# Will this change to a Trainium2 kernel pass its check?

The kernel runs 3 model parts in a row (whispe, codegen350, persimmon) on the 8 cores of one Trainium2 chip. It is written with Tile and Bass and kept as a source tree under src/, which a build step joins into one file. The check builds it, runs it in the instruction-level simulator with the race detector on, and compares the outputs with a reference. The source before the change passes.

## The change

~~~diff
--- a/src/codegen350/down.py
+++ b/src/codegen350/down.py
@@ -7,5 +7,5 @@
     pairs = [(k["c.mix"], k["c.wo"])] + [(k["c.hid"][:, m, :], k["c.wdn"][:, m, :]) for m in range(4)]
     for n, j in enumerate(tiles):
         down_tile(k, "c_down", banks[n], pairs, j, part[:, j, :])
-        send_partial(k, k["e.got1"][:, 1024 * j : 1024 * (j + 1)], part[:, j, :])
+        send_partial(k, k["e.got"][:, 1024 * j : 1024 * (j + 1)], part[:, j, :])
 
--- a/src/codegen350/hand_over.py
+++ b/src/codegen350/hand_over.py
@@ -5,7 +5,7 @@
     row(k, "c.bdn", k.ins["codegen350_b_down"])
 def total(k, rows, tiles, bank):
     k.live[f"c.total{rows.start}"] = ps = k.banks.f32("c_sum", bank, 2)
-    reduce_rows(k, ps[rows], [(j, partial(k, "e.got1", 1024 * j, 1024)) for j in tiles], rows, "c.bdn", (k["w.y"],))
+    reduce_rows(k, ps[rows], [(j, partial(k, "e.got", 1024 * j, 1024)) for j in tiles], rows, "c.bdn", (k["w.y"],))
 def store(k, rows):
     k.nc.scalar.copy(out=k["c.y"][rows, :], in_=k[f"c.total{rows.start}"][rows].rearrange("p a b -> p (a b)"))
 def to_rank0(k, rows, tiles):
--- a/src/codegen350/plan.py
+++ b/src/codegen350/plan.py
@@ -17,8 +17,8 @@
     Buffer("c.sin", (128, 512), BF16, "start", "c.qkv"),
 ]
 WORK = [
-    Buffer("c.angle", (128, 2, 4, 16), BF16, "start", "w.attend"),
-    Buffer("c.wide", (128, 2, 4, 128), BF16, "start", "w.attend"),
+    Buffer("c.angle", (128, 2, 4, 16), BF16, "w.attend", "w.out"),
+    Buffer("c.wide", (128, 2, 4, 128), BF16, "w.attend", "w.out"),
     Buffer("c.z", (64, 1024), BF16, "c.norm", "c.norm"),
     Buffer("c.hl", (128, 8, 64), BF16, "c.norm", "c.attend"),
     Buffer("c.raw", (128, 3, 512), BF16, "c.qkv", "c.qkv"),
--- a/src/common/kit.py
+++ b/src/common/kit.py
@@ -15,6 +15,10 @@
     def take(self, name):
         self.live[name] = self.arena.take(name)
         return self.live[name]
+    def take_rows(self, name, used):
+        tile = self.take(name)
+        self.nc.gpsimd.memset(tile[used:, :], 0.0)
+        return tile
     def __getitem__(self, name):
         return self.live[name]
     def local_rows(self, tile, source, tiles):
--- a/src/common/landing.py
+++ b/src/common/landing.py
@@ -4,8 +4,7 @@
     Buffer("e.mix", (128, 768), BF16, "start", "end"),
     Buffer("e.h0", (128, 4096), BF16, "start", "end"),
     Buffer("e.h1", (128, 2048), BF16, "start", "end"),
-    Buffer("e.got0", (128, 6144), BF16, "start", "end"),
-    Buffer("e.got1", (128, 4096), BF16, "start", "end"),
+    Buffer("e.got", (128, 6144), BF16, "start", "end"),
 ]
 BOXES = {"e.rows0": (8, 96, 1024), "e.rows1": (8, 64, 1024), "e.rows2": (8, 32, 2048)}
 SENDS = 28
--- a/src/common/stream.py
+++ b/src/common/stream.py
@@ -1,4 +1,5 @@
 from dataclasses import dataclass
+RING = 12
 @dataclass(frozen=True)
 class Load:
     buffer: str
@@ -6,13 +7,16 @@
     source: object
 class Stream:
     def __init__(self, kit):
-        self.kit = kit
+        self.kit, self.count = kit, 0
+        self.sems = [kit.tc.alloc_semaphore(f"stream{i}") for i in range(RING)]
     def run(self, loads):
         k = self.kit
         for one in loads:
-            if one.buffer not in k.live:
-                k.take(one.buffer)
-            k.nc.sync.dma_start(out=one.view(k[one.buffer]), in_=one.source(k.ins))
+            tile = k.live.get(one.buffer) or k.take(one.buffer)
+            sem = self.sems[self.count % RING]
+            self.count += 1
+            with k.tc.tile_critical(name=f"load_{one.buffer}", done={(sem, 16): [tile]}):
+                k.nc.sync.dma_start(out=one.view(tile), in_=one.source(k.ins)).then_inc(sem, 16)
 def blocked(name):
     return lambda ins: ins[name].rearrange("(p k) n -> p k n", k=8)
 def tall(name):
--- a/src/persimmon/config.py
+++ b/src/persimmon/config.py
@@ -3,5 +3,6 @@
 FIRST = 2
 WIDTH = 2048
 HIDDEN = 1024
+FIRST_COLUMN = 2048
 ROWS = slice(32, 64)
 
--- a/src/persimmon/down.py
+++ b/src/persimmon/down.py
@@ -1,6 +1,6 @@
 from src.common.ffn import down_tile
 from src.common.finish import send_partial
-from src.persimmon.config import TILES
+from src.persimmon.config import FIRST_COLUMN, TILES
 def run(k):
     part = k.take("p.part")
     for j in range(TILES):
@@ -9,5 +9,5 @@
             pairs = [(k["p.hid"][:, m, :], k[f"p.wdn{m // 2}"][:, m % 2, cols]) for m in range(8)]
             down_tile(k, "p_down", 4 + 2 * half if j == 0 else 2 * half, pairs, j, part[:, j, cols])
             at = 2048 * j + 1024 * half
-            send_partial(k, k["e.got0"][:, at : at + 1024], part[:, j, cols])
+            send_partial(k, k["e.got"][:, FIRST_COLUMN + at : FIRST_COLUMN + at + 1024], part[:, j, cols])
 
--- a/src/persimmon/finish.py
+++ b/src/persimmon/finish.py
@@ -1,14 +1,14 @@
 from src.common.finish import collect, reduce_rows
 from src.common.landing import partial
 from src.common.params import row
-from src.persimmon.config import FIRST, ROWS, TILES
+from src.persimmon.config import FIRST, FIRST_COLUMN, ROWS, TILES
 def load(k):
     row(k, "p.bdn", k.ins["persimmon_b_down"])
 def run(k):
     y, box = k.take("p.y"), k["e.rows2"]
     for half in range(2):
         cols, ps = slice(1024 * half, 1024 * (half + 1)), k.banks.f32("p_sum", 4 + 2 * half, 2)
-        parts = [(FIRST + i, partial(k, "e.got0", 2048 * i + 1024 * half, 1024)) for i in range(TILES)]
+        parts = [(FIRST + i, partial(k, "e.got", FIRST_COLUMN + 2048 * i + 1024 * half, 1024)) for i in range(TILES)]
         reduce_rows(k, ps[ROWS], parts, ROWS, "p.bdn", (k["c.y"],), cols.start)
         for n in range(2):
             at = slice(cols.start + 512 * n, cols.start + 512 * (n + 1))
--- a/src/persimmon/plan.py
+++ b/src/persimmon/plan.py
@@ -4,7 +4,7 @@
 SHARDS = {"persimmon_w_up": (None, AXES), "persimmon_b_up": (AXES,), "persimmon_w_down": (AXES, None)}
 WEIGHTS = [
     *(Buffer(f"p.wup{i}", (128, 4, 1024), BF16, "w.qkv", "p.up") for i in range(4)),
-    *(Buffer(f"p.wdn{i}", (128, 2, 2048), BF16, "w.up", "p.down") for i in range(4)),
+    *(Buffer(f"p.wdn{i}", (128, 2, 2048), BF16, "w.attend", "p.down") for i in range(4)),
 ]
 WORK = [
     Buffer("p.z", (64, 1024), BF16, "p.norm", "p.norm"),
--- a/src/schedule.py
+++ b/src/schedule.py
@@ -25,7 +25,7 @@
 from src.whispe import plan as w_plan
 from src.whispe import qkv as w_qkv
 STAGES = (
-    "start", "w.norm", "w.qkv", "w.attend", "w.out", "w.up", "w.down", "w.hand", "c.norm", "w.late", "c.qkv",
+    "start", "w.norm", "w.qkv", "w.values", "w.attend", "w.out", "w.up", "w.down", "w.hand", "c.norm", "w.late", "c.qkv", "w.last",
     "c.attend", "c.up", "c.down", "c.hand", "p.norm", "c.late", "p.up", "p.down", "p.finish", "end",
 )
 LEAD, TRAIL = range(4), range(4, 6)
@@ -39,19 +39,21 @@
     w_norm.load(k)
     w_qkv.load(k)
     k.stream.run(w_plan.LOADS + c_plan.LOADS)
-    for name in ("w.xl", "w.hi", "w.lo", "w.y"):
-        k.nc.gpsimd.memset(k.take(name)[w.MINE :, :], 0.0)
-    k.local_rows(k["w.xl"], k.ins["whispe_x"], w.TILES)
+    k.local_rows(k.take_rows("w.xl", w.MINE), k.ins["whispe_x"], w.TILES)
     w_attend.prepare(k)
-    for one in (w_out.load, w_up.load, w_hand.load, c_rotary.load, c_norm.load, c_up.load, c_hand.load):
+    for one in (w_out.load, w_up.load, w_hand.load, c_norm.load, c_up.load, c_hand.load):
         one(k)
     for one in (p_norm.load, p_up.load, p_finish.load):
         one(k)
     k.consts.late()
+def behind_values(k):
+    k.stream.run(p_plan.DOWN_LOADS)
+    c_rotary.load(k)
 def run(k):
     w_norm.run(k, w_qkv.Projections(k).step)
     k.stream.run(p_plan.UP_LOADS)
-    w_attend.run(k)
+    w_attend.run(k, lambda: behind_values(k))
+    w_out.prepare(k)
     w_out.project(k, w.LEAD, 2)
     warm(k, 7, 10)
     w_out.norm(k, w.LEAD)
@@ -62,10 +64,10 @@
     w_out.norm(k, w.TRAIL)
     w_out.send(k, w.TRAIL, 4, "e.h1", "w.hl1")
     w_up.run(k, w.LEAD, "e.h0", 4, 2)
-    k.stream.run(p_plan.DOWN_LOADS)
     w_down.run(k, LEAD, (0, 2, 4, 6), lambda j: j != 0 and w_down.send(k, 0 if j == 1 else j, j + 1))
     w_up.run(k, w.TRAIL, "e.h1", 0, 4, later=True)()
     k.nc.scalar.preload_act_table_set(EXP_SET)
+    k.take_rows("w.y", w.MINE)
     w_hand.total(k, w.LEAD, LEAD, 2)
     c_norm.norm(k)
     w_down.run(k, TRAIL, (4, 6), lambda j: None)
@@ -73,7 +75,7 @@
     w_down.send(k, 4, 6)
     w_hand.store(k, w.LEAD)
     c_attend.prepare(k)
-    k.nc.gpsimd.memset(k.take("c.y")[c.MINE.stop :, :], 0.0)
+    k.take_rows("c.y", c.MINE.stop)
     warm(k, 7, 16)
     c_qkv.project(k, 4)
     store_lead = c_up.run(k, c.LEAD, 0)
--- a/src/whispe/attend.py
+++ b/src/whispe/attend.py
@@ -32,12 +32,13 @@
         for h in range(2):
             a.scores(i, h)
             yield
-def run(k):
+def run(k, behind_values):
     a = k["w.att"]
     k.take("w.mix")
     for n, _ in enumerate(scores(a, 0)):
         if n:
             qkv.values(k, n - 1, 3 + n)
+    behind_values()
     a.max_row(0)
     fills = [(h, pair) for pair in range(3) for h in range(2)]
     for c in range(3):
--- a/src/whispe/ffn_down.py
+++ b/src/whispe/ffn_down.py
@@ -9,5 +9,5 @@
         then(j)
 def send(k, lo, hi):
     part = k["w.part"][:, lo:hi, :].rearrange("p a b -> p (a b)")
-    send_partial(k, k["e.got0"][:, 1024 * lo : 1024 * hi], part)
+    send_partial(k, k["e.got"][:, 1024 * lo : 1024 * hi], part)
 
--- a/src/whispe/hand_over.py
+++ b/src/whispe/hand_over.py
@@ -5,7 +5,7 @@
     row(k, "w.bdn", k.ins["whispe_b_down"])
 def total(k, rows, tiles, bank):
     k.live[f"w.total{rows.start}"] = ps = k.banks.f32("w_sum", bank, 2)
-    parts = [(j, partial(k, "e.got0", 1024 * j, 1024)) for j in tiles]
+    parts = [(j, partial(k, "e.got", 1024 * j, 1024)) for j in tiles]
     reduce_rows(k, ps[rows], parts, rows, "w.bdn", (k["w.hi"], k["w.lo"]))
 def store(k, rows):
     k.nc.scalar.copy(out=k["w.y"][rows, :], in_=k[f"w.total{rows.start}"][rows].rearrange("p a b -> p (a b)"))
--- a/src/whispe/out_proj.py
+++ b/src/whispe/out_proj.py
@@ -3,10 +3,15 @@
 from src.common.params import add_row, columns, row
 from src.common.transpose import BLOCKS, turn_rows
 from src.common.types import ALU
+from src.whispe.config import MINE
 def load(k):
     row(k, "w.bo", k.ins["whispe_b_o"])
     columns(k, "w.gm", k.ins["whispe_g_m"], BLOCKS)
     columns(k, "w.bm", k.ins["whispe_b_m"], BLOCKS)
+def prepare(k):
+    k.take("w.z")
+    for name in ("w.hi", "w.lo"):
+        k.take_rows(name, MINE)
 def project(k, rows, bank):
     nc, wo, mixg = k.nc, k["w.wo"], mixed(k, rows.start, rows.stop)
     k.live[f"w.sum{rows.start}"] = ps = k.banks.f32("w_out", bank, 2)
@@ -17,8 +22,6 @@
         for r in range(8):
             nc.tensor.matmul(out, lhsT=mixg[:, r, :], rhs=wo[:, r, cols], start=False, stop=r == 7)
 def norm(k, rows):
-    if "w.z" not in k.live:
-        k.take("w.z")
     normalize(k, k["w.z"], k[f"w.sum{rows.start}"], rows)
 def send(k, rows, bank, landing, hl):
     own, ps = k.take(hl), k[f"w.sum{rows.start}"][rows].rearrange("p a b -> p (a b)")
--- a/src/whispe/plan.py
+++ b/src/whispe/plan.py
@@ -9,7 +9,7 @@
 WEIGHTS = [
     Buffer("w.wq", (128, 8, 128), BF16, "start", "w.qkv"),
     Buffer("w.wk", (128, 8, 128), BF16, "start", "w.qkv"),
-    Buffer("w.wv", (128, 8, 128), BF16, "start", "w.attend"),
+    Buffer("w.wv", (128, 8, 128), BF16, "start", "w.values"),
     Buffer("w.wo", (128, 8, 1024), BF16, "start", "w.out"),
     Buffer("w.wup", (128, 8, 512), BF16, "start", "w.late"),
     Buffer("w.wdn", (128, 4, 1024), BF16, "start", "w.late"),
@@ -18,20 +18,20 @@
     Buffer("w.x", (128, 6, 1024), BF16, "start", "w.norm"),
     Buffer("w.xl", (128, 1024), BF16, "start", "w.out"),
     Buffer("w.junk", (128, 1024), BF16, "start", "w.norm"),
-    Buffer("w.h", (128, 8, 768), BF16, "w.norm", "w.attend"),
+    Buffer("w.h", (128, 8, 768), BF16, "w.norm", "w.values"),
     Buffer("w.q", (128, 2, 768), BF16, "start", "w.attend"),
     Buffer("w.k", (128, 2, 768), BF16, "start", "w.attend"),
     Buffer("w.v", (128, 2, 6, 128), BF16, "start", "w.attend"),
     Buffer("w.p", (128, 2, 2, 6, 256), BF16, "w.attend", "w.attend"),
     Buffer("w.mix", (128, 768), BF16, "w.attend", "w.out"),
-    Buffer("w.hi", (128, 1024), BF16, "start", "w.late"),
-    Buffer("w.lo", (128, 1024), BF16, "start", "w.late"),
+    Buffer("w.hi", (128, 1024), BF16, "w.out", "w.last"),
+    Buffer("w.lo", (128, 1024), BF16, "w.out", "w.last"),
     Buffer("w.z", (96, 1024), BF16, "w.out", "w.out"),
     Buffer("w.hl0", (128, 8, 64), BF16, "w.out", "w.late"),
     Buffer("w.hl1", (128, 8, 32), BF16, "w.out", "w.late"),
     Buffer("w.hid", (128, 4, 768), BF16, "w.up", "w.late"),
     Buffer("w.part", (128, 6, 1024), BF16, "w.down", "w.late"),
-    Buffer("w.y", (128, 1024), BF16, "start", "c.late"),
+    Buffer("w.y", (128, 1024), BF16, "w.hand", "c.late"),
 ]
 LOADS = [
     Load("w.wk", whole, blocked("whispe_w_k")),
~~~

## Review

The change merges two landing buffers into e.got, moves buffer lifetimes in the plans, and wraps stream loads in critical sections with twelve shared semaphores. Which files make up src/, so that the arena, the stream and the landing code can be found?

~~~text
$ wc -l src/*
    1 src/NAME
  206 src/build.py
   29 src/codegen350/attend.py
    7 src/codegen350/config.py
   10 src/codegen350/down.py
   14 src/codegen350/ffn_up.py
   12 src/codegen350/hand_over.py
   13 src/codegen350/norm_in.py
   42 src/codegen350/plan.py
   27 src/codegen350/qkv.py
   26 src/codegen350/rotary.py
   42 src/common/arena.py
   85 src/common/attention.py
   11 src/common/banks.py
   40 src/common/consts.py
   18 src/common/exchange.py
   43 src/common/ffn.py
   19 src/common/finish.py
   25 src/common/kit.py
   23 src/common/landing.py
   49 src/common/norms.py
   22 src/common/params.py
   21 src/common/stream.py
   18 src/common/transpose.py
   11 src/common/types.py
   32 src/main.py
    6 src/persimmon/config.py
   12 src/persimmon/down.py
   35 src/persimmon/ffn_up.py
   19 src/persimmon/finish.py
   14 src/persimmon/norm_in.py
   27 src/persimmon/plan.py
  107 src/schedule.py
   55 src/whispe/attend.py
    6 src/whispe/config.py
   12 src/whispe/ffn_down.py
   17 src/whispe/ffn_up.py
   13 src/whispe/hand_over.py
   50 src/whispe/norm_in.py
   28 src/whispe/out_proj.py
   43 src/whispe/plan.py
   35 src/whispe/qkv.py
 1325 total
~~~

The list shows 42 files, with the arena in src/common/arena.py and the stage order in src/schedule.py. How does the arena turn the first and last stage of a Buffer into a place, and what does it do when the space does not suffice?

~~~text
$ cat -n src/common/arena.py | sed -n '1,42p'
1	from dataclasses import dataclass
2	from concourse import mybir
3	ALIGN = 64
4	LIMIT = 190 * 1024
5	@dataclass(frozen=True)
6	class Buffer:
7	    name: str
8	    shape: tuple
9	    dtype: object
10	    born: str
11	    dies: str
12	    @property
13	    def size(self):
14	        n = 4 if self.dtype == mybir.dt.float32 else 2
15	        for d in self.shape[1:]:
16	            n *= d
17	        return -(-n // ALIGN) * ALIGN
18	def pack(buffers, stages):
19	    at = {s: i for i, s in enumerate(stages)}
20	    placed, where = [], {}
21	    for b in buffers:
22	        lo, hi = at[b.born], at[b.dies]
23	        assert lo <= hi, f"{b.name} dies before it is born"
24	        busy = sorted((o, o + s) for o, s, l, h in placed if l <= hi and lo <= h)
25	        spot = 0
26	        for start, end in busy:
27	            if start - spot >= b.size:
28	                break
29	            spot = max(spot, end)
30	        assert spot + b.size <= LIMIT, f"{b.name}: no room at {spot} for {b.size} bytes"
31	        assert b.name not in where, f"{b.name} is listed twice"
32	        placed.append((spot, b.size, lo, hi))
33	        where[b.name] = spot
34	    return where
35	class Arena:
36	    def __init__(self, pool, buffers, stages):
37	        self.pool = pool
38	        self.buffers = {b.name: b for b in buffers}
39	        self.where = pack(buffers, stages)
40	    def take(self, name):
41	        b = self.buffers[name]
42	        return self.pool.tile(list(b.shape), b.dtype, offset=self.where[name], name=name.replace(".", "_"))
~~~

The arena places each Buffer first-fit in list order, with inclusive stage intervals, asserts a limit of 190 * 1024 bytes, and take passes the fixed offset to pool.tile. In which order does src/schedule.py list the buffers and run the stages?

~~~text
$ cat -n src/schedule.py | sed -n '26,105p'
26	from src.whispe import qkv as w_qkv
27	STAGES = (
28	    "start", "w.norm", "w.qkv", "w.attend", "w.out", "w.up", "w.down", "w.hand", "c.norm", "w.late", "c.qkv",
29	    "c.attend", "c.up", "c.down", "c.hand", "p.norm", "c.late", "p.up", "p.down", "p.finish", "end",
30	)
31	LEAD, TRAIL = range(4), range(4, 6)
32	C_LEAD, C_TRAIL = range(2, 4), range(2)
33	def shards():
34	    return {**w_plan.SHARDS, **c_plan.SHARDS, **p_plan.SHARDS}
35	def buffers(tables):
36	    weights = [*w_plan.WEIGHTS, *c_plan.WEIGHTS, *p_plan.WEIGHTS]
37	    return [*tables, *landing.BUFFERS, *weights, *w_plan.WORK, *c_plan.WORK, *p_plan.WORK]
38	def load(k):
39	    w_norm.load(k)
40	    w_qkv.load(k)
41	    k.stream.run(w_plan.LOADS + c_plan.LOADS)
42	    for name in ("w.xl", "w.hi", "w.lo", "w.y"):
43	        k.nc.gpsimd.memset(k.take(name)[w.MINE :, :], 0.0)
44	    k.local_rows(k["w.xl"], k.ins["whispe_x"], w.TILES)
45	    w_attend.prepare(k)
46	    for one in (w_out.load, w_up.load, w_hand.load, c_rotary.load, c_norm.load, c_up.load, c_hand.load):
47	        one(k)
48	    for one in (p_norm.load, p_up.load, p_finish.load):
49	        one(k)
50	    k.consts.late()
51	def run(k):
52	    w_norm.run(k, w_qkv.Projections(k).step)
53	    k.stream.run(p_plan.UP_LOADS)
54	    w_attend.run(k)
55	    w_out.project(k, w.LEAD, 2)
56	    warm(k, 7, 10)
57	    w_out.norm(k, w.LEAD)
58	    w_out.send(k, w.LEAD, 4, "e.h0", "w.hl0")
59	    w_out.project(k, w.TRAIL, 0)
60	    c_rotary.tables(k)
61	    warm(k, 7, 10)
62	    w_out.norm(k, w.TRAIL)
63	    w_out.send(k, w.TRAIL, 4, "e.h1", "w.hl1")
64	    w_up.run(k, w.LEAD, "e.h0", 4, 2)
65	    k.stream.run(p_plan.DOWN_LOADS)
66	    w_down.run(k, LEAD, (0, 2, 4, 6), lambda j: j != 0 and w_down.send(k, 0 if j == 1 else j, j + 1))
67	    w_up.run(k, w.TRAIL, "e.h1", 0, 4, later=True)()
68	    k.nc.scalar.preload_act_table_set(EXP_SET)
69	    w_hand.total(k, w.LEAD, LEAD, 2)
70	    c_norm.norm(k)
71	    w_down.run(k, TRAIL, (4, 6), lambda j: None)
72	    c_norm.send(k, 0)
73	    w_down.send(k, 4, 6)
74	    w_hand.store(k, w.LEAD)
75	    c_attend.prepare(k)
76	    k.nc.gpsimd.memset(k.take("c.y")[c.MINE.stop :, :], 0.0)
77	    warm(k, 7, 16)
78	    c_qkv.project(k, 4)
79	    store_lead = c_up.run(k, c.LEAD, 0)
80	    c_qkv.values(k, 7)
81	    w_hand.total(k, w.TRAIL, TRAIL, 2)
82	    w_hand.store(k, w.TRAIL)
83	    w_hand.to_rank0(k, w.LEAD, LEAD)
84	    w_hand.to_rank0(k, w.TRAIL, TRAIL)
85	    c_attend.maxima(k, 1)
86	    c_attend.run(k, 1)
87	    store_lead()
88	    c_down.run(k, C_LEAD, (4, 6))
89	    k.nc.scalar.preload_act_table_set(EXP_SET)
90	    c_attend.maxima(k, 0)
91	    c_attend.run(k, 0)
92	    c_hand.total(k, c.LEAD, C_LEAD, 0)
93	    p_norm.norm(k)
94	    store_trail = c_up.run(k, c.TRAIL, 2)
95	    p_norm.send(k, 4)
96	    c_hand.store(k, c.LEAD)
97	    store_trail()
98	    c_down.run(k, C_TRAIL, (4, 6))
99	    p_up.prepare(k)
100	    p_up.run(k, (0,))
101	    c_hand.total(k, c.TRAIL, C_TRAIL, 6)
102	    c_hand.store(k, c.TRAIL)
103	    p_up.run(k, (1,))
104	    c_hand.to_rank0(k, c.LEAD, C_LEAD)
105	    c_hand.to_rank0(k, c.TRAIL, C_TRAIL)
~~~

src/common/landing.py holds the landing buffers from start to end; the entry point that builds pool and semaphores has not been seen. What does src/main.py set up, and with which pool kind?

~~~text
$ cat -n src/main.py | sed -n '1,32p'
1	from concourse import mybir
2	from src import schedule
3	from src.common import landing
4	from src.common.arena import Arena, Buffer
5	from src.common.banks import Banks
6	from src.common.consts import Consts
7	from src.common.exchange import Exchange, open_exchange
8	from src.common.kit import Kit
9	from src.common.params import ROWS_SHAPE
10	from src.common.stream import Stream
11	from src.common.types import BF16
12	ORDERED = {mybir.EngineType.PE, mybir.EngineType.Activation, mybir.EngineType.DVE}
13	TABLES = [
14	    Buffer("k.ident", (128, 128), BF16, "start", "end"),
15	    Buffer("k.select", (128, 6, 96), BF16, "start", "end"),
16	    Buffer("k.swap", (128, 128), BF16, "start", "end"),
17	    Buffer("k.mask_q", (128, 128), BF16, "start", "end"),
18	    Buffer("k.mask_k", (128, 128), BF16, "start", "end"),
19	    Buffer("k.ones", (128, 512), BF16, "start", "end"),
20	    Buffer("k.rows", ROWS_SHAPE, BF16, "start", "end"),
21	]
22	def input_shard_spec():
23	    return schedule.shards()
24	def tile_stack_whispe_codegen350_persimmon_kernel(tc, ins, outs):
25	    with tc.sbuf_pool(name="arena", bufs=1) as sbuf, tc.sbuf_pool(name="small", bufs=2) as small, tc.psum_pool(name="banks", bufs=1) as psum:
26	        k = Kit(tc, tc.nc, ins, outs, Arena(sbuf, schedule.buffers(TABLES), schedule.STAGES), Banks(psum), small)
27	        k.stream = Stream(k)
28	        with open_exchange(tc, landing.allocate(k), landing.SENDS) as handle, tc.manual_schedule(engines=ORDERED):
29	            k.exchange = Exchange(k, handle)
30	            k.consts = Consts(k)
31	            schedule.load(k)
32	            schedule.run(k)
~~~

src/main.py shows PE, Activation and DVE in manual program order, so the Pool and SP queues are left to Tile, and one manual-offset arena. What buffers and lifetimes does src/codegen350/plan.py list, for the packed offsets?

~~~text
$ cat -n src/codegen350/plan.py | sed -n '1,42p'
1	from src.common.arena import Buffer
2	from src.common.stream import Load, blocked, tall, whole
3	from src.common.types import AXES, BF16
4	SHARDS = {
5	    "codegen350_w_q": (None, AXES), "codegen350_w_k": (None, AXES), "codegen350_w_v": (None, AXES),
6	    "codegen350_w_o": (AXES, None), "codegen350_w_up": (None, AXES), "codegen350_b_up": (AXES,),
7	    "codegen350_w_down": (AXES, None),
8	}
9	WEIGHTS = [
10	    Buffer("c.wq", (128, 8, 128), BF16, "start", "c.qkv"),
11	    Buffer("c.wk", (128, 8, 128), BF16, "start", "c.qkv"),
12	    Buffer("c.wv", (128, 8, 128), BF16, "start", "c.qkv"),
13	    Buffer("c.wo", (128, 1024), BF16, "start", "c.late"),
14	    Buffer("c.wup", (128, 8, 512), BF16, "start", "c.late"),
15	    Buffer("c.wdn", (128, 4, 1024), BF16, "start", "c.late"),
16	    Buffer("c.cos", (128, 512), BF16, "start", "c.qkv"),
17	    Buffer("c.sin", (128, 512), BF16, "start", "c.qkv"),
18	]
19	WORK = [
20	    Buffer("c.angle", (128, 2, 4, 16), BF16, "start", "w.attend"),
21	    Buffer("c.wide", (128, 2, 4, 128), BF16, "start", "w.attend"),
22	    Buffer("c.z", (64, 1024), BF16, "c.norm", "c.norm"),
23	    Buffer("c.hl", (128, 8, 64), BF16, "c.norm", "c.attend"),
24	    Buffer("c.raw", (128, 3, 512), BF16, "c.qkv", "c.qkv"),
25	    Buffer("c.turn", (128, 4, 512), BF16, "c.qkv", "c.qkv"),
26	    Buffer("c.q", (128, 2, 512), BF16, "w.late", "c.late"),
27	    Buffer("c.k", (128, 2, 512), BF16, "w.late", "c.late"),
28	    Buffer("c.v", (128, 2, 4, 128), BF16, "w.late", "c.late"),
29	    Buffer("c.p", (128, 2, 2, 4, 256), BF16, "c.attend", "c.late"),
30	    Buffer("c.mix", (128, 512), BF16, "c.attend", "c.late"),
31	    Buffer("c.hid", (128, 4, 512), BF16, "c.up", "c.late"),
32	    Buffer("c.part", (128, 4, 1024), BF16, "c.down", "c.late"),
33	    Buffer("c.y", (128, 1024), BF16, "w.late", "p.finish"),
34	]
35	LOADS = [
36	    Load("c.wq", whole, blocked("codegen350_w_q")),
37	    Load("c.wk", whole, blocked("codegen350_w_k")),
38	    Load("c.wv", whole, blocked("codegen350_w_v")),
39	    Load("c.wup", whole, blocked("codegen350_w_up")),
40	    Load("c.wo", whole, lambda ins: ins["codegen350_w_o"][:, :]),
41	    Load("c.wdn", whole, tall("codegen350_w_down")),
42	]
~~~

src/main.py lists seven tables that are placed before the landing buffers and weights. What buffers, lifetimes, UP_LOADS and DOWN_LOADS does src/persimmon/plan.py list, so that the packed offsets can be computed?

~~~text
$ cat -n src/persimmon/plan.py | sed -n '1,27p'
1	from src.common.arena import Buffer
2	from src.common.stream import Load, whole
3	from src.common.types import AXES, BF16, F32
4	SHARDS = {"persimmon_w_up": (None, AXES), "persimmon_b_up": (AXES,), "persimmon_w_down": (AXES, None)}
5	WEIGHTS = [
6	    *(Buffer(f"p.wup{i}", (128, 4, 1024), BF16, "w.qkv", "p.up") for i in range(4)),
7	    *(Buffer(f"p.wdn{i}", (128, 2, 2048), BF16, "w.up", "p.down") for i in range(4)),
8	]
9	WORK = [
10	    Buffer("p.z", (64, 1024), BF16, "p.norm", "p.norm"),
11	    Buffer("p.zl", (128, 8, 32), BF16, "p.norm", "p.up"),
12	    Buffer("p.h", (128, 16, 256), BF16, "p.up", "p.up"),
13	    Buffer("p.relu", (128, 2, 256), F32, "p.up", "p.up"),
14	    Buffer("p.hid", (128, 8, 256), BF16, "p.up", "p.down"),
15	    Buffer("p.part", (128, 2, 2048), BF16, "p.down", "p.finish"),
16	    Buffer("p.y", (64, 2048), BF16, "p.finish", "p.finish"),
17	]
18	def _up(i):
19	    half, first = i // 2, 4 * (i % 2)
20	    def source(ins):
21	        rows = ins["persimmon_w_up"].rearrange("(h p k) n -> h p k n", h=2, k=8)
22	        return rows[half][:, first : first + 4, :]
23	    return Load(f"p.wup{i}", whole, source)
24	def _down(i):
25	    return Load(f"p.wdn{i}", whole, lambda ins: ins["persimmon_w_down"].rearrange("(m p) n -> p m n", p=128)[:, 2 * i : 2 * i + 2, :])
26	UP_LOADS = [_up(i) for i in range(4)]
27	DOWN_LOADS = [_down(i) for i in range(4)]
~~~

src/schedule.py runs w_attend.prepare in load and w_attend.run after the persimmon up loads. When does src/whispe/attend.py take w.mix and w.p, and does its loop issue every value tile before the point where the change calls behind_values?

~~~text
$ cat -n src/whispe/attend.py | sed -n '1,55p'
1	from src.common.attention import Attention
2	from src.common.landing import mixed
3	from src.common.types import ALU
4	from src.whispe import qkv
5	from src.whispe.config import LEAD, TOKENS, TRAIL
6	BANKS = {"s": (0, 2), "st": (4, 5), "av": 6, "row": 7}
7	def prepare(k):
8	    for x in "qkv":
9	        k.take(f"w.{x}")
10	    k.take("w.p")
11	    k.live["w.att"] = Attention(k, "w", TOKENS, False, BANKS)
12	    k["w.att"].prepare()
13	def owners(k, c):
14	    lead = c < 2
15	    n = 64 if lead else 32
16	    side = k["w.mix"][:, : 8 * 64] if lead else k["w.mix"][:, 8 * 64 :]
17	    view = side.rearrange("p (s j t) -> p j s t", s=8, t=16)
18	    j = 2 * c if lead else 0
19	    return view[:, j : j + 2]
20	def send(k, rows, n):
21	    src = k["w.mix"][:, 8 * rows.start : 8 * rows.stop]
22	    k.exchange.scatter(mixed(k, rows.start, rows.stop), src, "R p (S c) -> S p R c")
23	def emitter(k, c):
24	    def emit(h, mixed_rows, rec):
25	        own, split = owners(k, c)[64 * h : 64 * h + 64], "p (j s t) -> p j s t"
26	        k.nc.vector.tensor_tensor(
27	            out=own, in0=mixed_rows.rearrange(split, s=8, t=16), in1=rec.rearrange(split, s=8, t=16), op=ALU.mult
28	        )
29	    return emit
30	def scores(a, c):
31	    for i in (2 * c, 2 * c + 1):
32	        for h in range(2):
33	            a.scores(i, h)
34	            yield
35	def run(k):
36	    a = k["w.att"]
37	    k.take("w.mix")
38	    for n, _ in enumerate(scores(a, 0)):
39	        if n:
40	            qkv.values(k, n - 1, 3 + n)
41	    a.max_row(0)
42	    fills = [(h, pair) for pair in range(3) for h in range(2)]
43	    for c in range(3):
44	        ahead = scores(a, c + 1) if c < 2 else iter(())
45	        for n, (h, pair) in enumerate(fills[2 * (c > 0) :]):
46	            a.weights(c, h, pair)
47	            next(ahead, None)
48	        if c < 2:
49	            a.max_row(c + 1)
50	            for h, pair in fills[:2]:
51	                a.weights(c + 1, h, pair)
52	        a.values(c, emitter(k, c))
53	        if c == 1:
54	            send(k, LEAD, 64)
55	    send(k, TRAIL, 32)
~~~

src/main.py passes every Buffer through the arena, and take is the call that passes a Buffer's place to pool.tile. Where in src/ is each take or small-pool tile called, and in what shape is ROWS_SHAPE given?

~~~text
$ grep -rnE 'take\(|small\.tile|ROWS_SHAPE|\.tile\(' src
src/main.py:9:from src.common.params import ROWS_SHAPE
src/main.py:20:    Buffer("k.rows", ROWS_SHAPE, BF16, "start", "end"),
src/schedule.py:43:        k.nc.gpsimd.memset(k.take(name)[w.MINE :, :], 0.0)
src/schedule.py:76:    k.nc.gpsimd.memset(k.take("c.y")[c.MINE.stop :, :], 0.0)
src/common/params.py:5:ROWS_SHAPE = (65, 2048)
src/common/params.py:11:    out = k.live[name] = k.small.tile([PARTS, n], F32, name=name.replace(".", "_"), bufs=1)
src/common/landing.py:14:        k.take(b.name)
src/common/kit.py:15:    def take(self, name):
src/common/kit.py:16:        self.live[name] = self.arena.take(name)
src/common/arena.py:40:    def take(self, name):
src/common/arena.py:42:        return self.pool.tile(list(b.shape), b.dtype, offset=self.where[name], name=name.replace(".", "_"))
src/common/banks.py:9:        return self.pool.tile([parts, count, WIDE], F32, offset=bank * BANK, name=name)
src/common/banks.py:11:        return self.pool.tile(list(shape), BF16, offset=bank * BANK, name=name)
src/common/stream.py:14:                k.take(one.buffer)
src/common/consts.py:9:        self.ones = kit.take("k.ones")
src/common/consts.py:11:        kit.take("k.rows")
src/common/consts.py:12:        self.eps = kit.small.tile([PARTS, 1], F32, name="eps", bufs=1)
src/common/consts.py:23:        t = k.take(name)
src/common/attention.py:22:            self.nmax[c] = k.small.tile([PARTS, 2, 2], BF16, name=f"{self.tag}_nmax{c}", bufs=1)
src/common/attention.py:65:        rec = k.small.tile([PARTS, CHUNK], F32, name=f"{self.tag}_rec")
src/common/norms.py:5:    mv = k.small.tile([PARTS, len(xs), 2], F32, name="ln_mv")
src/common/norms.py:11:    stats = k.small.tile([PARTS, n, 6], F32, name="ln_stats")
src/common/norms.py:17:    sums = k.small.tile([PARTS, 3], F32, name="ln_sums")
src/common/norms.py:25:    rstd = k.small.tile([PARTS, mv.shape[1]], F32, name="ln_rstd")
src/common/norms.py:37:    shift = k.small.tile([PARTS, 1], F32, name="ln_shift")
src/whispe/ffn_down.py:5:        k.take("w.part")
src/whispe/ffn_up.py:10:        k.take("w.hid")
src/whispe/norm_in.py:9:    x = k.take("w.x")
src/whispe/norm_in.py:19:    mv = k.small.tile([PARTS, 3, 2], F32, name=f"w_mv{half}", bufs=1)
src/whispe/norm_in.py:41:    k.take("w.h")
src/whispe/norm_in.py:42:    k.take("w.junk")
src/whispe/out_proj.py:21:        k.take("w.z")
src/whispe/out_proj.py:24:    own, ps = k.take(hl), k[f"w.sum{rows.start}"][rows].rearrange("p a b -> p (a b)")
src/whispe/attend.py:9:        k.take(f"w.{x}")
src/whispe/attend.py:10:    k.take("w.p")
src/whispe/attend.py:37:    k.take("w.mix")
src/persimmon/down.py:5:    part = k.take("p.part")
src/persimmon/ffn_up.py:16:        k.take(name)
src/persimmon/norm_in.py:8:        t = k.live[f"p.{x}m"] = k.small.tile([PARTS, 2, BLOCKS], F32, name=f"p_{x}m", bufs=1)
src/persimmon/norm_in.py:11:    normalize(k, k.take("p.z"), k[f"c.total{ROWS.start}"], ROWS)
(51 lines in all)
~~~

The plans give the packed places: w.y at 45696 to 47743 and p.hid at 44160 to 48255 after the change, while c_hand.total of the trail (schedule line 101) comes after p_up.run of (0,). When does src/persimmon/ffn_up.py take and write p.hid?

~~~text
$ cat -n src/persimmon/ffn_up.py | sed -n '1,35p'
1	from src.common.landing import hidden
2	from src.common.params import tall_columns
3	from src.common.types import ACT, ALU, PARTS, SLICE
4	from src.persimmon.config import HIDDEN
5	def load(k):
6	    tall_columns(k, "p.bup", k.ins["persimmon_b_up"], HIDDEN // 128)
7	def spread(k, kb):
8	    half, fb = divmod(kb, 8)
9	    gain, bias = (k[f"p.{x}m"][:, half, fb : fb + 1] for x in "gb")
10	    out = k["p.h"][:, kb, :].rearrange("p (s c) -> p s c", s=8)
11	    k.nc.vector.tensor_scalar(
12	        out=out, in0=hidden(k, "e.h1", 32)[:, :, fb, :], scalar1=gain, scalar2=bias, op0=ALU.mult, op1=ALU.add
13	    )
14	def prepare(k):
15	    for name in ("p.relu", "p.h", "p.hid"):
16	        k.take(name)
17	def run(k, passes):
18	    nc, relu, h, hid = k.nc, k["p.relu"], k["p.h"], k["p.hid"]
19	    for first in (4 * i for i in passes):
20	        ps = k.banks.f32("p_up", first // 2, 2)
21	        for kb in range(16):
22	            if first == 0:
23	                spread(k, kb)
24	            for i in range(4):
25	                m, at = first + i, ps[:, i // 2, 256 * (i % 2) : 256 * (i % 2 + 1)]
26	                nc.tensor.matmul(
27	                    at, lhsT=k[f"p.wup{kb // 4}"][:, kb % 4, PARTS * m : PARTS * (m + 1)], rhs=h[:, kb, :],
28	                    start=kb == 0 and i % 2 == 0, stop=kb == 15, skip_group_check=True,
29	                )
30	        for i in range(4):
31	            m, split = first + i, "p (s j t) -> p s j t"
32	            pre = ps[:, i // 2, 256 * (i % 2) : 256 * (i % 2 + 1)].rearrange(split, s=8, t=SLICE)
33	            r = relu[:, m % 2, :].rearrange(split, s=8, t=SLICE)
34	            nc.scalar.activation(out=r, in_=pre, func=ACT.Relu, bias=k["p.bup"][:, m : m + 1])
35	            nc.vector.tensor_tensor(out=hid[:, m, :].rearrange("p (j s t) -> p s j t", s=8, t=SLICE), in0=r, in1=r, op=ALU.mult)
~~~

p.hid is taken at line 99, before w.y is read at line 101 by src/codegen350/hand_over.py line 8. What do docs/ say about a tile placed at an offset over an older tile, its slot, and its release?

~~~text
$ grep -rnE 'offset=|overlap|at an offset|fixed offset|done=' docs
(library or docs, not printed)
~~~

docs/trainium-docs/programming-models/02-tile.md, lines 48 to 66 on offsets and from line 118 on critical sections, hold the rules. What does the offset rule demand of an older tile whose bytes a newer tile writes, and what if the older is read afterwards?

~~~text
$ cat -n docs/trainium-docs/programming-models/02-tile.md | sed -n '46,72p'
(library or docs, not printed)
~~~

docs/trainium-docs/programming-models/02-tile.md has the done= rule from line 135 on, where shared semaphores are mentioned. Which waits, queues and increments does that rule allow and order for the twelve ring semaphores?

~~~text
$ cat -n docs/trainium-docs/programming-models/02-tile.md | sed -n '116,180p'
(library or docs, not printed)
~~~

Still open are the bodies of src/codegen350/norm_in.py, qkv.py and ffn_up.py and of src/common/ffn.py, none of which was read. Does the changed kernel pass the check?

## Verdict

1. Memory: repacking ends at c.wide, 188288 + 2048 = 190336, below LIMIT 194560.
2. Overlaps: by 02-tile.md line 48, tiles placed with offset= may overlap, and Tile holds a tile's first write back until the last use of every tile that was written before it on the same bytes. p.wdn0 and p.wdn1 cover w.h; attend.py issues values 0 to 2 before behind_values.
3. Heaviest risk: p.hid (44160 to 48255) covers w.y (45696 to 47743). DVE writes p.hid at line 100; PE reads w.y at line 101. DVE waits, but PE's pass-0 matmuls need the earlier spreads, not p.hid, so no cycle is visible. src/common/ffn.py was unread; the bank evacuations of line 98 remain open, likely harmless.
4. e.got: separate buffers guarded codegen before. Now its columns 0 to 4095 follow the whispe lead reads (line 69), through the send at line 72, if c_norm.norm reads that total (unread, likely). Persimmon uses 2048 to 6143: p_norm normalizes c.total32, summed at line 92, after the trail reads at line 81 in PE order.
5. Ring: a section's own increment of a semaphore listed in done= is held until the preceding section on it has its full count (02-tile.md line 157; increments from other cores are excepted in line 174).
6. take_rows zeroes the same rows before use; the moved takes precede their readers.

Forecast: passes.

## The check

~~~text
tile_stack_whispe_codegen350_persimmon.py: 40 modules, 1174 lines
Relative error of output 0 in the simulator: 3.464e-03
Relative error of output 1 in the simulator: 4.919e-03
Relative error of output 2 in the simulator: 5.699e-03
1 passed
~~~

## What the pass rests on

The check passed with errors of at most 5.699e-03, so columns 2048 to 6143 of e.got were safe for persimmon. With columns 0 to 4095 the j=0 partial would meet the codegen trail columns, read at line 101 of the schedule listed before the change. Where in lib/concourse/tile.py does wait_inc stand?

~~~text
$ grep -rnE 'def wait_inc|acquire=' lib/concourse/tile.py
(library or docs, not printed)
~~~

The check passed, and persimmon's reuse of e.got likely rests on its column choice. Which sends, gathers and collects stand in src/schedule.py between the p_norm send and the persimmon down stage after the change?

~~~text
$ cat -n src/schedule.py | sed -n '90,109p'
90	    c_down.run(k, C_LEAD, (4, 6))
91	    k.nc.scalar.preload_act_table_set(EXP_SET)
92	    c_attend.maxima(k, 0)
93	    c_attend.run(k, 0)
94	    c_hand.total(k, c.LEAD, C_LEAD, 0)
95	    p_norm.norm(k)
96	    store_trail = c_up.run(k, c.TRAIL, 2)
97	    p_norm.send(k, 4)
98	    c_hand.store(k, c.LEAD)
99	    store_trail()
100	    c_down.run(k, C_TRAIL, (4, 6))
101	    p_up.prepare(k)
102	    p_up.run(k, (0,))
103	    c_hand.total(k, c.TRAIL, C_TRAIL, 6)
104	    c_hand.store(k, c.TRAIL)
105	    p_up.run(k, (1,))
106	    c_hand.to_rank0(k, c.LEAD, C_LEAD)
107	    c_hand.to_rank0(k, c.TRAIL, C_TRAIL)
108	    p_down.run(k)
109	    p_finish.run(k)
~~~

The schedule shows the trail total at line 103, before p_up.run of (1,) and the gathers to rank 0 at lines 106 and 107, then p_down at 108. The grep pointed to lib/concourse/tile.py line 727 for wait_inc. Which instructions wait for the arrivals of a wait_inc?

~~~text
$ cat -n lib/concourse/tile.py | sed -n '727,800p'
(library or docs, not printed)
~~~

The schedule shows p_down after the gathers of lines 106 and 107; where the collective's sends are ordered is open. What does lib/concourse/tile.py say from line 629 on about releases, acquires and the landing buffers of other cores?

~~~text
$ cat -n lib/concourse/tile.py | sed -n '615,690p'
(library or docs, not printed)
~~~

The wait_inc docstring says, among other things, that on this core any access to an acquire= buffer that comes after the call is held until the arrivals are in. Does the kernel still pass if persimmon lands in columns 0 to 4095 of e.got?

FIRST_COLUMN = 2048 puts the persimmon partials on e.got columns whose reads precede the p_norm exchange: codegen tiles 2 and 3 are summed before p_norm, and whispe tiles 2 to 5 earlier on PE. With 0, persimmon tile 0 lands on codegen tiles 0 and 1, which c_hand.total reads at schedule line 103, after p_norm.send at line 97. No later exchange that a peer's p_down data needs carries proof of those reads, so a peer's send and this core's matmul reads should be unordered, reported as a RaceCondition.

~~~diff
--- a/src/persimmon/config.py
+++ b/src/persimmon/config.py
@@ -3,6 +3,6 @@
 FIRST = 2
 WIDTH = 2048
 HIDDEN = 1024
-FIRST_COLUMN = 2048
+FIRST_COLUMN = 0
 ROWS = slice(32, 64)
 
~~~

The build likely succeeds, and the simulator's race detector should stop with a RaceCondition on e.got between a peer's persimmon send into columns 0 to 2047 and a PE matmul of c_hand.total for the codegen trail.

~~~text
tile_stack_whispe_codegen350_persimmon.py: 40 modules, 1174 lines
E   concourse.bass_interp.WorkerRaceCondition: Worker process crashed during simulation: 1 (exit code 1), 2 (exit code 1), 3 (exit code 1), 4 (exit code 1), 7 (exit code 1), 8 (exit code 1)
E   Worker 1 raised bass_rust.RaceCondition: Multi-core race on e_got_106: prior op issued by core 0, current op issued by core 3 (detected on core 0)
E   WRITE(e_got_106) without proper synchronization with prior op READ(e_got_106) which is core 0 PE instruction #1602, but this WRITE is only synchronized with core 0 PE instructions through #1468.
E   Prior Instruction I-1639 :  PE Matmult wait:S[DMAHOSTGEN3_88]>=80 out=[dt.float32@c_sum_1636_set:[[1024, 32], [1, 512]]] in=[dt.bfloat16@e_got_106_set:[[6144, 128], [1, 512]], dt.bfloat16@k_select_237_set:[[576, 128], [1, 32]]] start_tensor_calc=False stop_tensor_calc=False tile_size=(128, 32) tile_position=(0, 0) ldweights=False  layer=timed_kernel
E   Current Instruction I-1748 :  PL RemoteDMABroadcastHostgenTriggerAnt wait:S[Activation_88]>=134 out=[dt.bfloat16@e_got_106_set:[[6144, 128], [1, 1024]]] in=[dt.bfloat16@p_part_1727_set:[[4096, 128], [1, 1024]]] contiguous_bytes=2048 remote_sem=135 remote_sem_name=collective_22_88 local_sem_update=SyncUpdate(sync_type='semaphore', id=164, ant_name='DMAHOSTGEN3_88', update_mode='sem-add-imm', update_value=16, update_reg=None) src_stride_d=4194304 src_stride_i=262144 src_stride_j=0 dst_stride_s=4194304 dst_stride_i=262144 dst_stride_j=0 dim_i=16 dim_j=1 dst_shared=False cce=0 cce_dtype=0 replica_group_size=8 port_peer_only=False  layer=timed_kernel
E   Prior READ AP: PhysicalAccessPattern(ap=[[6144, 128], [1, 512]], offset=0, dtype=dt.bfloat16, dynamic_ap_info=None, memref='e_got_106', memsetref='e_got_106_set', shape_register=None, bass_ap=None)
E   Current WRITE AP: PhysicalAccessPattern(ap=[[6144, 16], [1, 1024]], offset=294912, dtype=dt.bfloat16, dynamic_ap_info=None, memref='e_got_106', memsetref='e_got_106_set', shape_register=None, bass_ap=None)
E   Shadow view of prior READ:811
E   Shadow view of current WRITE:1206
E   Prior Instruction Traceback:
E     File "test_sim_stack_whispe_codegen350_persimmon.py", line 1161, in test_tile_stack_whispe_codegen350_persimmon
E       _rtest()
E     File "test_sim_stack_whispe_codegen350_persimmon.py", line 867, in test_tile_stack_whispe_codegen350_persimmon
E       _ret = tile_stack_whispe_codegen350_persimmon_kernel(tc, ins, outs)
E     File "src/main.py:32, in tile_stack_whispe_codegen350_persimmon_kernel
E       schedule__run(k)
E     File "src/schedule.py:103, in schedule__run
E       codegen350_hand_over__total(k, codegen350_config__TRAIL, schedule__C_TRAIL, 6)
E     File "src/codegen350/hand_over.py:8, in codegen350_hand_over__total
E       common_finish__reduce_rows(k, ps[rows], [(j, common_landing__partial(k, "e.got", 1024 * j, 1024)) for j in tiles], rows, "c.bdn", (k["w.y"],))
E     File "src/common/finish.py:13, in common_finish__reduce_rows
E       nc.tensor.matmul(ps[:, n, :], lhsT=sel[:, j, rows], rhs=got[:, wide], start=False, stop=i == len(parts) - 1)
E   Current Instruction Traceback:
E     File "test_sim_stack_whispe_codegen350_persimmon.py", line 1161, in test_tile_stack_whispe_codegen350_persimmon
E       _rtest()
E     File "test_sim_stack_whispe_codegen350_persimmon.py", line 867, in test_tile_stack_whispe_codegen350_persimmon
E       _ret = tile_stack_whispe_codegen350_persimmon_kernel(tc, ins, outs)
E     File "src/main.py:32, in tile_stack_whispe_codegen350_persimmon_kernel
E       schedule__run(k)
E     File "src/schedule.py:108, in schedule__run
E       persimmon_down__run(k)
E     File "src/persimmon/down.py:12, in persimmon_down__run
E       common_finish__send_partial(k, k["e.got"][:, persimmon_config__FIRST_COLUMN + at : persimmon_config__FIRST_COLUMN + at + 1024], part[:, j, cols])
E     File "src/common/finish.py:4, in common_finish__send_partial
E       k.exchange.scatter(got, part, "R (S t) c -> S (R t) c")
E     File "src/common/exchange.py:16, in scatter
E       self._send(dst, src, rearrange=pattern)
E     File "src/common/exchange.py:7, in _send
E       inc = self.handle.remote_dma_broadcast_einops(dst, src, remote_sem=sem, **how)
E     File "concourse/tile.py", line 989, in remote_dma_broadcast_einops
E     File "concourse/bass.py", line 830, in remote_dma_broadcast_einops
E   (The other workers' errors are in this exception's `raised`, and on stderr.)
1 failed
~~~

## Why

The changed kernel passed with whispe, codegen and persimmon partials sharing e.got. In src/persimmon/config.py, FIRST_COLUMN = 2048 puts persimmon on columns 2048 to 6143; in src/schedule.py their earlier readers, the whispe totals and the codegen lead total, stand before p_norm.send. With FIRST_COLUMN = 0 the run raised RaceCondition on e.got: core 3's persimmon send met core 0's codegen trail read, PE instruction #1602, while the send was synchronized with core 0's PE only through #1468. That bears out the column choice. The runs do not isolate p_norm.send as the ordering, nor the parts of the p.hid overlap with w.y and of the stream semaphores.

In these runs, persimmon sends held on landing columns whose earlier readers all stood before p_norm.send in the schedule, and raced on columns that the codegen trail total read after p_norm.send.

Read before the verdict: src/common/arena.py:1-42, src/schedule.py:26-105, src/main.py:1-32, src/codegen350/plan.py:1-42, src/persimmon/plan.py:1-27, src/whispe/attend.py:1-55, src/persimmon/ffn_up.py:1-35, docs/trainium-docs/programming-models/02-tile.md:46-72, docs/trainium-docs/programming-models/02-tile.md:116-180.
